# Will this change to a Trainium2 kernel pass its check?

The kernel runs 3 model parts in a row (gemma1b, dsv2, olmo1) on the 8 cores of one Trainium2 chip. It is written with Tile and Bass and kept as a source tree under src/, which a build step joins into one file. The check builds it, runs it in the instruction-level simulator with the race detector on, and compares the outputs with a reference. The source before the change passes.

## The change

~~~diff
--- a/src/common/leave.py
+++ b/src/common/leave.py
@@ -1,10 +1,10 @@
 from src.common.arena import half
-def rows(nc, s, banks, ident, src, tokens, tiles, out, first=()):
+def rows(nc, s, banks, ident, src, tokens, tiles, out, first=(), each=8):
     pe, act, dve = s.pe, s.act, s.dve
     for line, count in first:
         nc.tensor.wait_ge(line.sem, count)
-    for g, at in enumerate(range(0, tiles, 8)):
-        n = min(8, tiles - at)
+    for g, at in enumerate(range(0, tiles, each)):
+        n = min(each, tiles - at)
         for k in range(n):
             last = nc.tensor.transpose(half(banks[g])[:tokens, 128 * k : 128 * k + 128], src(at + k), ident[:, :])
         full = pe.up(last)
--- a/src/dsv2/output.py
+++ b/src/dsv2/output.py
@@ -3,9 +3,9 @@
 from src.dsv2.config import OWN, SPLIT
 HALF = 128 * SPLIT
 def rows(env, m, half, every, place):
-    c, bank, nat = env.c, env.banks[2 + half], (m.nat0, m.nat1)[half]
-    with env.lanes.section("dsv2.rows", [m.y1t, c.ident, nat, bank]) as s:
-        leave.rows(env.nc, s, [bank], c.ident, lambda k: m.y1t[:, SPLIT * half + k, :], OWN, SPLIT, nat)
+    c, banks, nat = env.c, env.banks[2:4], (m.nat0, m.nat1)[half]
+    with env.lanes.section("dsv2.rows", [m.y1t, c.ident, nat, *banks]) as s:
+        leave.rows(env.nc, s, banks, c.ident, lambda k: m.y1t[:, SPLIT * half + k, :], OWN, SPLIT, nat, each=SPLIT // 2)
     env.nc.scalar.dma_start(place(every[half])(0), nat[:OWN, :])
 def buffers(env):
     return [env.nc.dram_tensor(f"y1_all{half}", [8 * OWN, HALF], BF16) for half in range(2)]
--- a/src/olmo1/plan.py
+++ b/src/olmo1/plan.py
@@ -14,6 +14,7 @@
     "rs": (A + 20704, [128, 8], F32),
     "h": (A + 20512, [128, 16, 6], BF16),
     "hall": (A + 13280, [128, 8, 16, 6], BF16),
+    "hp": (A + 17504, [128, 16, 48], BF16),
     "qk": (A + 14816, [128, 192], BF16),
     "turned": (A + 15200, [128, 192], F32),
     "qr": (A + 15968, [128, 192], BF16),
--- a/src/olmo1/token.py
+++ b/src/olmo1/token.py
@@ -2,15 +2,16 @@
 from src.olmo1.config import HEADS, PAIRS, SEQS, TILES
 def run(env, m):
     nc, lanes, c, b = env.nc, env.lanes, env.c, env.banks
-    uses = [m.hall, m.wq, m.wk, m.wv, m.qk, m.turned, m.qr, m.vt, m.prod, c.turn64, c.gain, *b[:3]]
+    uses = [m.hall, m.hp, m.wq, m.wk, m.wv, m.qk, m.turned, m.qr, m.vt, m.prod, c.turn64, c.gain, *b[:3]]
     with lanes.section("olmo.token", uses) as s:
         pe, act, dve = s.pe, s.act, s.dve
+        nc.tensor.wait_ge(dve.sem, dve.up(nc.vector.tensor_copy(m.hp[:].rearrange("p n (c t) -> p c n t", c=8), m.hall[:])))
         for i, w in enumerate((m.wq, m.wk, m.wv)):
             bank = b[0] if i < 2 else b[1]
             for h in range(HEADS):
                 at = PAIRS * (i % 2) + SEQS * h
                 for k in range(TILES):
-                    last = nc.tensor.matmul(bank[:, at : at + SEQS], w[:, k, 128 * h : 128 * h + 128], m.hall[:, :, k, :], start=k == 0, stop=k == TILES - 1)
+                    last = nc.tensor.matmul(bank[:, at : at + SEQS], w[:, k, 128 * h : 128 * h + 128], m.hp[:, k, :], start=k == 0, stop=k == TILES - 1)
             if i:
                 full = pe.up(last)
             if i == 1:
--- a/src/schedule.py
+++ b/src/schedule.py
@@ -113,7 +113,7 @@
         r.gather(3, d.y0a[:, FOLDED:, :])
         d_latent.run(env, d)
         r.gather(4, d.lat[:])
-        stream.sent(env.lanes, [g.pause])
+        stream.sent(env.lanes)
         stream.gate()
         stream.run([load] for load in lifts[1:3])
         nc.scalar.preload_act_table_set(GELU)
@@ -147,7 +147,7 @@
         d_attn_out.run(env, d, True)
         r.gather(4, d.h2b0[:])
         r.gather(5, d.h2b1[:])
-        stream.sent(env.lanes, [g.pause, g.pause, g.pause])
+        stream.sent(env.lanes, [g.pause, g.pause])
         env.nc.scalar.preload_act_table_set(SILU)
         d_ffn.lift(env, d)
 def dsv2_ffn(env, d, g, o):
@@ -155,7 +155,7 @@
     stream.gate()
     stream.run(d_layer.lower_loads(env, d))
     more = o_layer.loads(env, o)
-    stream.run((more["k"][:2], more["k"][2:]))
+    stream.run((more["k"][:1], more["k"][1:2]))
     env.nc.scalar.preload_act_table_set(LOG_EXP)
     g_fold.start(env, g, True)
     d_ffn.pack_more(env, d)
@@ -176,7 +176,7 @@
         env.stream.run((more["qkv"][:1], more["qkv"][1:]))
         g_output.own(env, g, y0)
         r.to_rank0(6, g.nat[:48, :], g_output.place(y0))
-        d_ffn.lift_piece(env, d, 3, 6)
+        d_ffn.lift_piece(env, d, 3, 5)
         nc.scalar.preload_act_table_set(LOG_EXP)
         d_fold.first(env, d)
         o_cache.run(env, o, 0)
@@ -185,15 +185,19 @@
         o_entry.finish(env, o)
         r.gather(1, o.h[:])
         r.scatter(5, d.y1t[:, :, 0:6].rearrange("p (s n) t -> p s n t", s=8))
-        env.stream.sent(env.lanes)
+        env.stream.sent(env.lanes, [g.pause, g.pause])
         env.stream.gate()
-        env.stream.run((more["v"], more["wo"]))
+        env.stream.run((more["k"][2:], more["v"], more["wo"]))
         o_scores.prepare(env, o)
+        nc.scalar.preload_act_table_set(SILU)
+        d_ffn.lift_piece(env, d, 5, 6)
+        nc.scalar.preload_act_table_set(LOG_EXP)
+        d_ffn.lower_piece(env, d, 0, 4)
+        o_token.run(env, o)
+        d_ffn.lower_piece(env, d, 4, 9)
+        r.scatter(3, d.partb0[:])
         o_cache.run(env, o, 2)
         o_cache.run(env, o, 3)
-        d_ffn.lower_piece(env, d, 0, 9)
-        o_token.run(env, o)
-        r.scatter(3, d.partb0[:])
         d_ffn.lower_piece(env, d, 9, 14, o_scores.products(env, o, each=4))
         o_scores.weights(env, o)
         d_ffn.lower_piece(env, d, 14, 16)
~~~

## Review

The diff adds the tile hp to src/olmo1/plan.py at A + 17504 with shape [128, 16, 48] in BF16, which is 1536 bytes for each partition. Which tiles in this plan overlap the range from A + 17504 to A + 19040?

~~~text
$ cat -n src/olmo1/plan.py | sed -n '1,70p'
1	from src.common.arena import BF16, F32, WEIGHT as W, WORK as A
2	TABLE = {
3	    **{f"k{i}": (W + 71424 + 6144 * i, [128, 24, 128], BF16) for i in range(4)},
4	    "v": (W + 46848, [128, 96, 128], BF16),
5	    "wq": (W + 96000, [128, 16, 256], BF16),
6	    "wk": (W + 104192, [128, 16, 256], BF16),
7	    "wv": (W + 138752, [128, 16, 256], BF16),
8	    "wo0": (W + 112384, [128, 8, 256], BF16),
9	    "wo1": (W + 146944, [128, 8, 256], BF16),
10	    "mean": (A + 3264, [128, 6], F32),
11	    "cen": (A + 2496, [128, 16, 6], F32),
12	    "cg": (A + 2880, [128, 16, 6], F32),
13	    "sq": (A + 20320, [128, 16, 6], BF16),
14	    "rs": (A + 20704, [128, 8], F32),
15	    "h": (A + 20512, [128, 16, 6], BF16),
16	    "hall": (A + 13280, [128, 8, 16, 6], BF16),
17	    "qk": (A + 14816, [128, 192], BF16),
18	    "turned": (A + 15200, [128, 192], F32),
19	    "qr": (A + 15968, [128, 192], BF16),
20	    "vt": (A + 16352, [128, 96], F32),
21	    "prod": (A + 16736, [128, 96], F32),
22	    "s": (A + 17120, [128, 96], F32),
23	    "st": (A + 17504, [128, 16], F32),
24	    "p": (A + 17568, [128, 128], BF16),
25	    "inv": (A + 17824, [128, 96], F32),
26	    "ps": (A + 11520, [128, 128], BF16),
27	    "pt": (A + 11776, [128, 2, 96], BF16),
28	    "new": (A + 18528, [128, 128], F32),
29	    "t": (A + 19040, [128, 96], F32),
30	    "mix": (A + 19424, [128, 2, 48], BF16),
31	    "mixall": (A + 52256, [128, 8, 2, 48], BF16),
32	    "res": (A + 30400, [128, 8, 2, 6], BF16),
33	    "yt": (A + 30592, [128, 96], BF16),
34	    "rows": (A + 7424, [128, 1792], BF16),
35	    "y": (A + 31296, [128, 256], BF16),
36	}
~~~

The plan shows hp, A + 17504 to A + 19040, sharing bytes with st, p, inv and new; k0 to k3 lie from W + 71424 to W + 96000. From the diff's hunks in src/schedule.py: which sections and loads run between the moved stream, lift, token and cache calls?

~~~text
$ cat -n src/schedule.py | sed -n '142,221p'
142	        g_ffn.lower_piece(env, g, 0, 4)
143	        d_attn_out.run(env, d, False)
144	        r.gather(3, d.h2a[:])
145	        g_ffn.lower_piece(env, g, 4, 9)
146	        r.scatter(6, g.partb[:])
147	        d_attn_out.run(env, d, True)
148	        r.gather(4, d.h2b0[:])
149	        r.gather(5, d.h2b1[:])
150	        stream.sent(env.lanes, [g.pause, g.pause, g.pause])
151	        env.nc.scalar.preload_act_table_set(SILU)
152	        d_ffn.lift(env, d)
153	def dsv2_ffn(env, d, g, o):
154	    stream = env.stream
155	    stream.gate()
156	    stream.run(d_layer.lower_loads(env, d))
157	    more = o_layer.loads(env, o)
158	    stream.run((more["k"][:2], more["k"][2:]))
159	    env.nc.scalar.preload_act_table_set(LOG_EXP)
160	    g_fold.start(env, g, True)
161	    d_ffn.pack_more(env, d)
162	    g_fold.finish(env, g, True, env.c.y0t)
163	    env.nc.scalar.preload_act_table_set(SILU)
164	    d_ffn.lift_piece(env, d, 0, 3, split=SPLIT)
165	    d_ffn.lower(env, d)
166	    g_output.rows(env, g)
167	def tail(env, g, d, o, outs):
168	    nc, tc = env.nc, env.tc
169	    y0, y1 = g_output.buffer(env), d_output.buffers(env)
170	    into = [d.sumsa[:], o.hall[:], o.mixall[:], d.sumsb0[:], d.sumsb1[:], o.res[:], y0[:], y1[0][:], y1[1][:], o.rows[:]]
171	    with Round(tc, into) as r:
172	        r.scatter(0, d.parta[:])
173	        env.stream.sent(env.lanes)
174	        env.stream.gate()
175	        more = o_layer.loads(env, o)
176	        env.stream.run((more["qkv"][:1], more["qkv"][1:]))
177	        g_output.own(env, g, y0)
178	        r.to_rank0(6, g.nat[:48, :], g_output.place(y0))
179	        d_ffn.lift_piece(env, d, 3, 6)
180	        nc.scalar.preload_act_table_set(LOG_EXP)
181	        d_fold.first(env, d)
182	        o_cache.run(env, o, 0)
183	        o_entry.start(env, o, d.y1t)
184	        o_cache.run(env, o, 1)
185	        o_entry.finish(env, o)
186	        r.gather(1, o.h[:])
187	        r.scatter(5, d.y1t[:, :, 0:6].rearrange("p (s n) t -> p s n t", s=8))
188	        env.stream.sent(env.lanes)
189	        env.stream.gate()
190	        env.stream.run((more["v"], more["wo"]))
191	        o_scores.prepare(env, o)
192	        o_cache.run(env, o, 2)
193	        o_cache.run(env, o, 3)
194	        d_ffn.lower_piece(env, d, 0, 9)
195	        o_token.run(env, o)
196	        r.scatter(3, d.partb0[:])
197	        d_ffn.lower_piece(env, d, 9, 14, o_scores.products(env, o, each=4))
198	        o_scores.weights(env, o)
199	        d_ffn.lower_piece(env, d, 14, 16)
200	        r.scatter(4, d.partb1[:])
201	        o_scores.flip(env, o)
202	        o_mix.run(env, o)
203	        r.gather(2, o.mix[:])
204	        on_rank0(tc, lambda: g_output.store(env, y0, outs[0], after=r.last_send()))
205	        d_fold.second(env, d, 0)
206	        d_output.rows(env, d, 0, y1, g_output.place)
207	        r.to_rank0(7, d.nat0[:32, :], g_output.place(y1[0]))
208	        on_rank0(tc, lambda: d_output.store(env, y1, 0, outs[1]))
209	        d_fold.second(env, d, 1)
210	        d_output.rows(env, d, 1, y1, g_output.place)
211	        r.to_rank0(8, d.nat1[:32, :], g_output.place(y1[1]))
212	        o_output.project(env, o)
213	        r.to_rank0(9, o.y[:48, :], o_output.place(o.rows))
214	        on_rank0(tc, lambda: (o_output.store_own(env, o, outs[2]), d_output.store(env, y1, 1, outs[1]), o_output.store(env, o, outs[2])))
~~~

The schedule shows k loaded in dsv2_ffn and v with wo after the second gate in tail; the diff changes the arguments of sent and run. How does the stream class that owns sent, gate and run order its queues?

~~~text
$ grep -rnE '^|pause' src/common/stream.py
1:class Stream:
2:    DEPTH = 8
3:    def __init__(self, tc):
4:        self.tc, self.turn = tc, 0
5:        self.sems = [tc.alloc_semaphore(f"stream{i}") for i in range(self.DEPTH)]
6:        self.left, self.ticks, self.need = tc.alloc_semaphore("left"), 0, 0
7:    def sent(self, lanes, pause=()):
8:        with lanes.section("sent", list(pause[:1])) as s:
9:            s.pool.up(self.tc.nc.gpsimd.nop())
10:            for t in pause:
11:                self.tc.nc.gpsimd.wait_ge(s.pool.sem, s.pool.n)
12:                s.pool.up(self.tc.nc.gpsimd.memset(t[:], 0.0))
13:            self.tc.nc.gpsimd.nop().then_inc(self.left, 1)
14:        self.ticks += 1
15:    def gate(self):
16:        self.need = self.ticks
17:    def batch(self, *loads, queue=None):
18:        queue = queue or self.tc.nc.sync
19:        sem = self.sems[self.turn % self.DEPTH]
20:        loads = list(loads)
21:        tensors = list({id(load[0]): load[0] for load in loads}.values())
22:        with self.tc.tile_critical(name=f"load{self.turn}", done={(sem, 16 * len(loads)): [t[:] for t in tensors]}):
23:            if self.need:
24:                queue.wait_ge(self.left, self.need)
25:                self.need = 0
26:            for tensor, source, *dst in loads:
27:                queue.dma_start(dst[0] if dst else tensor[:], source).then_inc(sem, 16)
28:        self.turn += 1
29:    def run(self, batches):
30:        for loads in batches:
31:            self.batch(*loads)
32:def pieces(tensor, source, cuts, dst=None):
33:    dst = tensor[:] if dst is None else dst
34:    edges = [0, *cuts, source.shape[1]]
35:    return [(tensor, source[:, a:z, :], dst[:, a:z, :]) for a, z in zip(edges, edges[1:])]
~~~

The lines show sent holding a section only on pause[:1], memsetting it on gpsimd, then raising left; batch takes sems[turn % 8] and gates on left. From g.pause in the diff: where does the pause tile lie, and which calls use it?

~~~text
$ grep -rnE 'pause|stream\.(sent|gate|run|batch)|\+ (29|30|31|32|33|34|35|36|37|38|39|4[0-9]|5[0-9])[0-9]{3},|"(n|p)at[01]"|y1t"' src
src/olmo1/plan.py:4:    "v": (W + 46848, [128, 96, 128], BF16),
src/olmo1/plan.py:31:    "mixall": (A + 52256, [128, 8, 2, 48], BF16),
src/olmo1/plan.py:32:    "res": (A + 30400, [128, 8, 2, 6], BF16),
src/olmo1/plan.py:33:    "yt": (A + 30592, [128, 96], BF16),
src/olmo1/plan.py:35:    "y": (A + 31296, [128, 256], BF16),
src/gemma1b/plan.py:9:    "up0": (W + 37632, [128, 4, 864], BF16),
src/gemma1b/plan.py:10:    "up1": (W + 44544, [128, 5, 864], BF16),
src/gemma1b/plan.py:11:    "down0": (W + 53184, [128, 7, 640], BF16),
src/gemma1b/plan.py:17:    "rs": (A + 49600, [128, 48], F32),
src/gemma1b/plan.py:27:    "vt": (A + 47008, [128, 2, 384], BF16),
src/gemma1b/plan.py:28:    "v": (A + 43168, [128, 3, 256], BF16),
src/gemma1b/plan.py:33:    "pause": (W + 79744, [128, 1024], BF16),
src/gemma1b/plan.py:41:    "st": (A + 29376, [128, 16], F32),
src/gemma1b/plan.py:42:    "mix": (A + 29440, [128, 2, 192], BF16),
src/gemma1b/plan.py:45:    "ysums0": (A + 49792, [128, 8, 5, 24], BF16),
src/gemma1b/plan.py:46:    "ysums1": (A + 51712, [128, 8, 4, 24], BF16),
src/gemma1b/plan.py:47:    "t": (A + 30208, [128, 9, 48], F32),
src/gemma1b/plan.py:48:    "h20": (A + 31936, [128, 5, 32], BF16),
src/gemma1b/plan.py:49:    "h21": (A + 32256, [128, 4, 32], BF16),
src/gemma1b/plan.py:50:    "h2c": (A + 32512, [128, 9, 16], BF16),
src/gemma1b/plan.py:51:    "x1": (A + 45280, [128, 9, 32], F32),
src/gemma1b/plan.py:53:    "hall0": (A + 32800, [128, 8, 5, 32], BF16),
src/gemma1b/plan.py:54:    "hall1": (A + 35360, [128, 8, 4, 32], BF16),
src/gemma1b/plan.py:55:    "hallc": (A + 37408, [128, 8, 9, 16], BF16),
src/gemma1b/plan.py:58:    "hidb": (A + 52096, [128, 7, 128], BF16),
src/gemma1b/plan.py:64:    "sumsb": (A + 49792, [128, 8, 9, 16], BF16),
src/schedule.py:57:        stream.batch(*loads, queue=nc.scalar)
src/schedule.py:59:    stream.run(([rows[0]], setup.own_angles(env.ins, t, pid), [wv], [rows[1]], [wq], setup.query_angles(env.ins, env.c, t, pid)))
src/schedule.py:67:        stream.sent(env.lanes)
src/schedule.py:68:        stream.gate()
src/schedule.py:70:        stream.run(([wo], [lifts[0]], [lifts[1]]))
src/schedule.py:80:        stream.sent(env.lanes)
src/schedule.py:81:        stream.gate()
src/schedule.py:82:        stream.batch(lifts[2])
src/schedule.py:86:        stream.sent(env.lanes, [g.pause])
src/schedule.py:91:    stream.gate()
src/schedule.py:94:    stream.run(([more["w_kv"]], down0, down1, [more["w_q"]], [more["w_lift"]], more["w_o"]))
src/schedule.py:106:        stream.sent(env.lanes)
src/schedule.py:107:        stream.gate()
src/schedule.py:108:        stream.batch(lifts[0])
(80 lines in all)
~~~

The pause tile is at W + 79744, 2048 bytes long, so it lies inside k1, W + 77568 to W + 83712; the diff now memsets it in tail after k1 loads. Is k1 still read after o_cache.run on 1, in scores or elsewhere in src/olmo1?

~~~text
$ grep -rnE 'm\.k[0-9]?\b|"k[0-9{]|getattr|\bks\b|section\(|def |TABLE|lanes\.|o\.k|m\.(st|new|inv|p)\b' src/olmo1
src/olmo1/mix.py:4:def run(env, m):
src/olmo1/mix.py:6:    with env.lanes.section("olmo.mix", [m.v, m.pt, m.vt, m.t, m.inv, m.mix, b[4], b[5]]) as s:
src/olmo1/mix.py:14:        t = dve.up(nc.vector.tensor_copy(m.inv[:], new))
src/olmo1/mix.py:16:        t = dve.up(nc.vector.tensor_tensor(m.inv[:], m.inv[:], past, ALU.add))
src/olmo1/mix.py:18:        inv = softmax.inverse(nc, s, m.inv[:], m.inv[:], t, dve)
src/olmo1/mix.py:24:        s.free(dve, dve.up(nc.vector.tensor_tensor(m.mix[:].rearrange("p h t -> p (h t)"), m.t[:], m.inv[:], ALU.mult)), m.mix)
src/olmo1/config.py:7:def cached(pair):
src/olmo1/output.py:4:def project(env, m):
src/olmo1/output.py:6:    with lanes.section("olmo.project", [m.mixall, m.wo0, m.wo1, m.res, m.yt, m.y, c.ident, b[6], b[7]]) as s:
src/olmo1/output.py:20:def place(every):
src/olmo1/output.py:22:def store_own(env, m, out):
src/olmo1/output.py:24:def store(env, m, out):
src/olmo1/layer.py:2:def loads(env, m):
src/olmo1/layer.py:8:        "k": [(t, k[:, CHUNK // 2 * i : CHUNK // 2 * (i + 1), :], wide(t)) for i, t in enumerate((m.k0, m.k1, m.k2, m.k3))],
src/olmo1/plan.py:2:TABLE = {
src/olmo1/plan.py:3:    **{f"k{i}": (W + 71424 + 6144 * i, [128, 24, 128], BF16) for i in range(4)},
src/olmo1/cache.py:4:def run(env, m, chunk):
src/olmo1/cache.py:6:    keys = (m.k0, m.k1, m.k2, m.k3)[chunk]
src/olmo1/cache.py:7:    with env.lanes.section("olmo.cache", [keys, c.ident, *b]) as s:
src/olmo1/scores.py:5:def products(env, m, each=3):
src/olmo1/scores.py:7:    keys = (m.k0, m.k1, m.k2, m.k3)
src/olmo1/scores.py:8:    def steps(s):
src/olmo1/scores.py:25:def weights(env, m):
src/olmo1/scores.py:27:    with env.lanes.section("olmo.weights", [m.st, m.p, m.ps, m.new, b[1], b[3]]) as s:
src/olmo1/scores.py:29:        st = lambda i: m.st[:PAIRS, i : i + 1]
src/olmo1/scores.py:36:        act.up(nc.scalar.activation(m.p[:PAIRS, :], b[1][:PAIRS, :128], ACT.Exp, bias=st(2), scale=SCALE))
src/olmo1/scores.py:39:        dve.up(nc.vector.tensor_copy(m.ps[:PAIRS, HALF:], m.p[:PAIRS, :HALF]))
src/olmo1/scores.py:40:        dve.up(nc.vector.tensor_copy(m.ps[:PAIRS, :HALF], m.p[:PAIRS, HALF:]))
src/olmo1/scores.py:41:        dve.up(nc.vector.tensor_copy(m.new[:PAIRS, :], st(3).to_broadcast([PAIRS, 128])))
src/olmo1/scores.py:42:def prepare(env, m):
src/olmo1/scores.py:44:def flip(env, m):
src/olmo1/scores.py:46:    with env.lanes.section("olmo.flip", [m.p, m.ps, m.pt, m.new, c.ident, c.ident32, c.ones, b[2], b[4], b[6]]) as s:
src/olmo1/scores.py:48:        flipped = pe.up(nc.tensor.transpose(half(b[2])[:, :PAIRS], m.p[:PAIRS, :], c.ident[:PAIRS, :PAIRS]))
src/olmo1/scores.py:50:        nc.tensor.matmul(b[4][:, :PAIRS], m.new[:PAIRS, :], c.ident32[:PAIRS, :PAIRS], start=True, stop=True)
src/olmo1/token.py:3:def run(env, m):
src/olmo1/token.py:6:    with lanes.section("olmo.token", uses) as s:
src/olmo1/entry.py:4:def start(env, m, x):
src/olmo1/entry.py:6:    with env.lanes.section("olmo.centre", [x, m.mean, m.cen, m.cg, m.sq, c.ones, c.gain, bank]) as s:
src/olmo1/entry.py:19:def finish(env, m):
src/olmo1/entry.py:21:    with env.lanes.section("olmo.entry", [m.cg, m.sq, m.rs, m.h, c.ones, c.eps, bank]) as s:
~~~

The grep shows keys taken from k0 to k3 in src/olmo1/scores.py line 7 as well as in cache.py line 6, so k1 has a second user. From line 7: is k1 read by products after the pause memsets?

~~~text
$ cat -n src/olmo1/scores.py | sed -n '1,60p'
1	from concourse import mybir
2	from src.common.arena import half
3	from src.common.consts import ACT, ALU
4	from src.olmo1.config import CHUNK, HALF, PAIRS, SCALE, SEQS, cached
5	def products(env, m, each=3):
6	    nc, c, b = env.nc, env.c, env.banks
7	    keys = (m.k0, m.k1, m.k2, m.k3)
8	    def steps(s):
9	        for _ in range(12):
10	            yield
11	        nc.tensor.matmul(b[3][:PAIRS, 0:1], m.prod[:, :], c.ones32[:, :], start=True, stop=True)
12	        for pair in range(PAIRS):
13	            chunk, at = divmod(cached(pair), CHUNK)
14	            last = nc.tensor.matmul(b[0][:, pair : pair + 1], keys[chunk][:, at, :], m.qr[:, pair : pair + 1], start=True, stop=True)
15	            if pair % each == each - 1 and pair < PAIRS - 1:
16	                yield
17	        nc.vector.wait_ge(s.pe.sem, s.pe.up(last))
18	        copied = s.dve.up(nc.vector.tensor_copy(m.s[:], b[0][:, :PAIRS]))
19	        for _ in range(5):
20	            yield
21	        nc.tensor.wait_ge(s.dve.sem, copied)
22	        done = s.pe.up(nc.tensor.transpose(b[1][:PAIRS, :128], m.s[:, :], c.ident32[:, :]))
23	        s.free(s.pe, done, b[1], b[3])
24	    return (*keys, m.qr, m.s, m.prod, c.ident32, c.ones32, b[0], b[1], b[3]), steps
25	def weights(env, m):
26	    nc, b = env.nc, env.banks
27	    with env.lanes.section("olmo.weights", [m.st, m.p, m.ps, m.new, b[1], b[3]]) as s:
28	        act, dve = s.act, s.dve
29	        st = lambda i: m.st[:PAIRS, i : i + 1]
30	        a = dve.up(nc.vector.reduce_max(st(0), b[1][:PAIRS, :128], axis=mybir.AxisListType.X))
31	        nc.vector.wait_ge(dve.sem, a)
32	        a = dve.up(nc.vector.tensor_tensor(st(1), st(0), b[3][:PAIRS, 0:1], ALU.max))
33	        nc.vector.wait_ge(dve.sem, a)
34	        a = dve.up(nc.vector.tensor_scalar(st(2), st(1), -SCALE, None, ALU.mult))
35	        nc.scalar.wait_ge(dve.sem, a)
36	        act.up(nc.scalar.activation(m.p[:PAIRS, :], b[1][:PAIRS, :128], ACT.Exp, bias=st(2), scale=SCALE))
37	        e = act.up(nc.scalar.activation(st(3), b[3][:PAIRS, 0:1], ACT.Exp, bias=st(2), scale=SCALE))
38	        nc.vector.wait_ge(act.sem, e)
39	        dve.up(nc.vector.tensor_copy(m.ps[:PAIRS, HALF:], m.p[:PAIRS, :HALF]))
40	        dve.up(nc.vector.tensor_copy(m.ps[:PAIRS, :HALF], m.p[:PAIRS, HALF:]))
41	        dve.up(nc.vector.tensor_copy(m.new[:PAIRS, :], st(3).to_broadcast([PAIRS, 128])))
42	def prepare(env, m):
43	    env.nc.gpsimd.memset(m.pt[:], 0.0)
44	def flip(env, m):
45	    nc, c, b = env.nc, env.c, env.banks
46	    with env.lanes.section("olmo.flip", [m.p, m.ps, m.pt, m.new, c.ident, c.ident32, c.ones, b[2], b[4], b[6]]) as s:
47	        pe, act, dve = s.pe, s.act, s.dve
48	        flipped = pe.up(nc.tensor.transpose(half(b[2])[:, :PAIRS], m.p[:PAIRS, :], c.ident[:PAIRS, :PAIRS]))
49	        flopped = pe.up(nc.tensor.transpose(half(b[6])[:, :PAIRS], m.ps[:PAIRS, :], c.ident[:PAIRS, :PAIRS]))
50	        nc.tensor.matmul(b[4][:, :PAIRS], m.new[:PAIRS, :], c.ident32[:PAIRS, :PAIRS], start=True, stop=True)
51	        nc.vector.wait_ge(pe.sem, flipped)
52	        nc.scalar.wait_ge(pe.sem, flopped)
53	        for h in range(2):
54	            rows, cols = slice(64 * h, 64 * h + 64), slice(SEQS * h, SEQS * h + SEQS)
55	            plain = dve.up(nc.vector.tensor_copy(m.pt[rows, h, cols], half(b[2])[rows, cols]))
56	            other = act.up(nc.scalar.copy(m.pt[rows, 1 - h, cols], half(b[6])[rows, cols]))
57	        nc.tensor.wait_ge(dve.sem, plain)
58	        nc.tensor.wait_ge(act.sem, other)
59	        for j in range(2):
60	            last = nc.tensor.matmul(b[4][:, 128 : 128 + PAIRS], c.ones[:, :], m.pt[:, j, :], start=j == 0, stop=j == 1)
~~~

The grep of src/olmo1 named cache.py line 6, where a chunk of keys is chosen, and line 7, where its section opens. From that line: does run on chunk 1 write the result back into k1 or only read it?

~~~text
$ cat -n src/olmo1/cache.py | sed -n '1,40p'
1	from src.common.arena import half
2	from src.olmo1.config import CHUNK, HALF
3	BANKS = ((0, 1, 2), (3, 4, 0), (1, 2, 3), (4, 0, 1))
4	def run(env, m, chunk):
5	    nc, c, b = env.nc, env.c, [env.banks[i] for i in BANKS[chunk]]
6	    keys = (m.k0, m.k1, m.k2, m.k3)[chunk]
7	    with env.lanes.section("olmo.cache", [keys, c.ident, *b]) as s:
8	        pe, act, dve = s.pe, s.act, s.dve
9	        freed = []
10	        for g, at in enumerate(range(0, CHUNK, 8)):
11	            bank = half(b[g % len(b)])
12	            if g >= len(b):
13	                line, count = freed[g - len(b)]
14	                nc.tensor.wait_ge(line.sem, count)
15	            for i in range(8):
16	                end = nc.tensor.transpose(bank[:, 128 * i : 128 * i + 128], keys[:, at + i, :], c.ident[:, :])
17	            full = pe.up(end)
18	            order = lambda ap, names: ap.rearrange(f"p ({names} s) -> p b j h s", b=4, j=2, h=2, s=HALF)
19	            dst, got = order(keys[:, at : at + 8, :].rearrange("p n e -> p (n e)"), "b h j"), order(bank[:, :], "b j h")
20	            if (g + chunk) % 2:
21	                nc.vector.wait_ge(pe.sem, full)
22	                freed.append((dve, dve.up(nc.vector.tensor_copy(dst, got))))
23	            else:
24	                nc.scalar.wait_ge(pe.sem, full)
25	                freed.append((act, act.up(nc.scalar.copy(dst, got))))
~~~

The two files show cache.run writing the reordered keys back into k1 and scores.products line 14 reading keys[1] later. The diff's plan imports its bases from src/common/arena.py: how are these overlapping tiles made?

~~~text
$ cat -n src/common/arena.py | sed -n '1,60p'
1	from types import SimpleNamespace
2	from concourse import mybir
3	BF16, F32 = mybir.dt.bfloat16, mybir.dt.float32
4	CONST, WORK, WEIGHT, END = 0, 7616, 61696, 212800
5	class Arena:
6	    def __init__(self, nc, stack):
7	        self.nc = nc
8	        self.base = -(-nc.sbuf_base // 64) * 64
9	        self.slab = stack.enter_context(nc.sbuf_tensor("arena", [128, END // 4], F32, align_bytes=64))
10	        assert nc.sbuf_base - self.base >= END, (nc.sbuf_base, self.base)
11	        self.banks = [stack.enter_context(nc.psum_tensor(f"bank{i}", [128, 512], F32)) for i in range(8)]
12	    def lay(self, prefix, table):
13	        out = {}
14	        for name, (at, shape, dtype) in table.items():
15	            size = 2 if dtype == BF16 else 4
16	            for n in shape[1:]:
17	                size *= n
18	            assert at % 32 == 0 and at + size <= END, (prefix, name, at, size)
19	            out[name] = self.nc.alloc_sbuf_tensor_at(f"{prefix}_{name}", shape, dtype, offset=self.base + at)
20	        return SimpleNamespace(**out)
21	def half(bank):
22	    return bank[:, :].bitcast(BF16)
~~~

The line 14 read of keys[1] and the write-back in cache.py set the conflict with the pause memset in sent. For the way a conflict would surface: which lines of the libraries report a read of bytes owned by another tensor or unwritten?

~~~text
$ grep -rnE 'uninit|unwritten|another tensor|overwritten|stale|clobber|different tensor|owner' lib/concourse
(library or docs, not printed)
~~~

Arena.lay places every tile at a fixed offset in one slab and gives no lifetime. From alloc_sbuf_tensor_at in arena.py line 19: what do the pages say of tensors sharing bytes and of reading bytes last written through another tensor?

~~~text
$ grep -rnE '(read|reads|reading).{0,60}(other tensor|another tensor|another tile|not written|never written|unwritten|uninitiali[sz]ed|NaN)|alloc_sbuf_tensor_at.{0,40}|(overlap|alias).{0,50}(tensor|bytes).{0,40}(written|write|last|own)' docs
(library or docs, not printed)
~~~

The grep pointed, among others, to docs/trainium-docs/programming-models/02-tile.md lines 154, 160 and 323. From line 154: do the rules around it, such as item 5, also report a read of bytes an alias has since written?

~~~text
$ cat -n docs/trainium-docs/programming-models/02-tile.md | sed -n '148,182p'
(library or docs, not printed)
~~~

In the changed program tail's memsets follow cache.run on 1 and precede products; the lines read show no report of a bad read. From cached(pair), CHUNK in scores.py and lift_piece in the diff: which k1 slots get read, and which weight tiles share bytes with v, k2 or wo?

~~~text
$ grep -rnE '(PAIRS|CHUNK|SEQS)[A-Z, ]*=|def cached|divmod\(pair|return .*(pair|slot|head)|\(W \+' src
src/olmo1/config.py:1:WIDTH, TILES, OWN, SEQS = 2048, 16, 6, 48
src/olmo1/config.py:3:PAIRS = HEADS * SEQS
src/olmo1/config.py:4:CHUNK = 24
src/olmo1/config.py:7:def cached(pair):
src/olmo1/config.py:8:    h, col = divmod(pair, SEQS)
src/olmo1/plan.py:3:    **{f"k{i}": (W + 71424 + 6144 * i, [128, 24, 128], BF16) for i in range(4)},
src/olmo1/plan.py:4:    "v": (W + 46848, [128, 96, 128], BF16),
src/olmo1/plan.py:5:    "wq": (W + 96000, [128, 16, 256], BF16),
src/olmo1/plan.py:6:    "wk": (W + 104192, [128, 16, 256], BF16),
src/olmo1/plan.py:7:    "wv": (W + 138752, [128, 16, 256], BF16),
src/olmo1/plan.py:8:    "wo0": (W + 112384, [128, 8, 256], BF16),
src/olmo1/plan.py:9:    "wo1": (W + 146944, [128, 8, 256], BF16),
src/gemma1b/plan.py:4:    "wk1": (W + 2048, [128, 5, 256], BF16),
src/gemma1b/plan.py:5:    "wv": (W + 4608, [128, 9, 256], BF16),
src/gemma1b/plan.py:6:    "wq": (W + 9216, [128, 9, 256], BF16),
src/gemma1b/plan.py:7:    "wo": (W + 13824, [128, 2, 1152], BF16),
src/gemma1b/plan.py:8:    "gate": (W + 22080, [128, 9, 864], BF16),
src/gemma1b/plan.py:9:    "up0": (W + 37632, [128, 4, 864], BF16),
src/gemma1b/plan.py:10:    "up1": (W + 44544, [128, 5, 864], BF16),
src/gemma1b/plan.py:11:    "down0": (W + 53184, [128, 7, 640], BF16),
src/gemma1b/plan.py:12:    "down1": (W + 62144, [128, 7, 512], BF16),
src/gemma1b/plan.py:24:    "xq": (W + 69312, [128, 2, 1152], BF16),
src/gemma1b/plan.py:25:    "sqq": (W + 73920, [128, 9, 192], BF16),
src/gemma1b/plan.py:33:    "pause": (W + 79744, [128, 1024], BF16),
src/dsv2/plan.py:3:    "wkv": (W + 69312, [128, 16, 576], BF16),
src/dsv2/plan.py:4:    "wq": (W + 87744, [128, 16, 384], BF16),
src/dsv2/plan.py:5:    "wqr": (W + 100032, [128, 9, 128], BF16),
src/dsv2/plan.py:6:    "lift": (W + 104128, [128, 4, 512], BF16),
src/dsv2/plan.py:7:    "wo": (W + 108224, [128, 2, 2048], BF16),
src/dsv2/plan.py:8:    "gate0": (W + 116480, [128, 5568], BF16),
src/dsv2/plan.py:9:    "gate1": (W + 127616, [128, 5568], BF16),
src/dsv2/plan.py:11:    "up1": (W + 11136, [128, 5568], BF16),
src/dsv2/plan.py:12:    "down0": (W + 22272, [128, 6, 1024], BF16),
src/dsv2/plan.py:13:    "down1": (W + 34560, [128, 6, 1024], BF16),
src/dsv2/plan.py:17:    "yall0": (W + 138752, [128, 8, 5, 32], BF16),
src/dsv2/plan.py:18:    "yall1": (W + 141312, [128, 8, 4, 32], BF16),
src/dsv2/plan.py:19:    "sqall": (W + 143360, [128, 9, 256], BF16),
src/dsv2/plan.py:41:    "sm": (W + 146944, [128, 4, 256], F32),
src/dsv2/plan.py:43:    "p": (W + 138752, [128, 4, 256], BF16),
src/dsv2/plan.py:44:    "inv": (W + 140800, [128, 2, 256], F32),
(41 lines in all)
~~~

The grep gave CHUNK 24 and SEQS 48 but not the body of cached past line 8, so the slots of k1 are not listed one by one; its W lines put wkv and wq of dsv2 on bytes of k2. They do not show dsv2's up0. Does the check report a read of k1 bytes that belong to pause?

## Verdict

1. The change loads k0 and k1 in dsv2_ffn, and in tail calls sent with g.pause twice after o_cache.run on 1. Before, tail's sent calls had no pause tile.
2. src/gemma1b/plan.py line 33 puts pause at W + 79744, 1024 * 2 = 2048 bytes, up to W + 81792. src/olmo1/plan.py line 3 puts k1 at W + 71424 + 6144 = W + 77568, up to W + 83712. Pause lies inside k1.
3. cache.py lines 19 to 25 write the reordered keys into k1. stream.py line 12 then memsets pause. scores.py line 14 reads keys[chunk] later, and no load refills k1. In the program the memset lands between write and read. This hazard should fire.
4. Slots of k1 are 256 bytes; (79744 - 77568) / 256 = 8.5, so slots 8 to 16 are hit. products likely reads them, as 96 pairs fill 4 * 24 slots; the body of cached was not read in full.
5. hp overlaps st, p, inv and new, but after token weights writes st, p and new, and mix writes inv: closed by schedule, scores.py lines 27 to 41 and mix.py lines 14 and 16.
6. gate0 starts at W + 116480, outside v, k2 and wo0; dsv2's up0 was not printed: open. Reused stream semaphores, banks[2:4] and act tables: open, weighed lower.
7. The read takes bytes that are now pause's: bad read.

Forecast: bad read.

## The check

~~~text
tile_stack_gemma1b_dsv2_olmo1.py: 48 modules, 1986 lines
E   concourse.bass_interp.WorkerFailure: Worker process crashed during simulation: 1 (exit code 1), 2 (exit code 1), 4 (exit code 1), 5 (exit code 1), 6 (exit code 1), 7 (exit code 1), 8 (exit code 1)
E   Worker 1 raised RuntimeError: Attempt to read data for sbuf tensor timed_kernel/olmo_k1_248 (id: 161) accessed memory that's potentially conflicting with
E     - timed_kernel/gemma_pause_141 (debug: Some(OpDebugInfo(OpDebugInfoData { op_name: None, tensorizer_id: None, filename: Some("tile_stack_gemma1b_dsv2_olmo1.py"), lineno: Some(22), bass_funcname: Some("common_arena__Arena.lay"), kernel_name: Some("test_tile_stack_gemma1b_dsv2_olmo1:timed_kernel"), 
E    [len(self.mem_ids) = 209]
E   caused by RuntimeError: in instruction I-3327: OpDebugInfo(OpDebugInfoData { op_name: None, tensorizer_id: None, filename: Some("tile_stack_gemma1b_dsv2_olmo1.py"), lineno: Some(87), bass_funcname: Some("common_order__Engine.__getattr__.<locals>.call"), kernel_name: Some("test_tile_stack_gemma1b_dsv2_olmo1:timed_kernel"), 
E   (The other workers' errors are in this exception's `raised`, and on stderr.)
1 failed
~~~

## Finding the cause

Yes: the check reports a read through olmo_k1 of bytes last written through gemma_pause. The tail call is to keep its pause, so a new place for that tile is wanted; k2 starts at W + 83712 and loads after the call. Which tiles of this gemma plan reach W + 83712 to W + 85760?

~~~text
$ cat -n src/gemma1b/plan.py | sed -n '1,70p'
1	from src.common.arena import BF16, CONST, F32, WEIGHT as W, WORK as A
2	TABLE = {
3	    "wk0": (W, [128, 4, 256], BF16),
4	    "wk1": (W + 2048, [128, 5, 256], BF16),
5	    "wv": (W + 4608, [128, 9, 256], BF16),
6	    "wq": (W + 9216, [128, 9, 256], BF16),
7	    "wo": (W + 13824, [128, 2, 1152], BF16),
8	    "gate": (W + 22080, [128, 9, 864], BF16),
9	    "up0": (W + 37632, [128, 4, 864], BF16),
10	    "up1": (W + 44544, [128, 5, 864], BF16),
11	    "down0": (W + 53184, [128, 7, 640], BF16),
12	    "down1": (W + 62144, [128, 7, 512], BF16),
13	    "xo": (A, [128, 1152], BF16),
14	    "xt": (A + 2304, [128, 9, 48], F32),
15	    "sq": (A + 4032, [128, 9, 48], BF16),
16	    "xg": (A + 4896, [128, 9, 48], F32),
17	    "rs": (A + 49600, [128, 48], F32),
18	    "kprod": (A + 6624, [128, 4, 48], F32),
19	    "ksq": (A + 7392, [128, 2, 48], BF16),
20	    "krs": (A + 7584, [128, 48], F32),
21	    "kvo": (A + 7776, [128, 4, 48], BF16),
22	    "kvall": (A + 8160, [128, 8, 4, 48], BF16),
23	    "xgo": (A + 11232, [128, 9, 48], BF16),
24	    "xq": (W + 69312, [128, 2, 1152], BF16),
25	    "sqq": (W + 73920, [128, 9, 192], BF16),
26	    "xgq": (A + 20544, [128, 9, 192], BF16),
27	    "vt": (A + 47008, [128, 2, 384], BF16),
28	    "v": (A + 43168, [128, 3, 256], BF16),
29	    "qprod": (A + 15168, [128, 4, 192], F32),
30	    "qsq": (A + 18240, [128, 2, 192], BF16),
31	    "rq": (A + 19008, [128, 2], F32),
32	    "rs2": (A + 19072, [128, 48], F32),
33	    "pause": (W + 79744, [128, 1024], BF16),
34	    "qt": (A + 19776, [128, 2, 192], BF16),
35	    "sm": (A + 20544, [128, 2, 384], F32),
36	    "p": (A + 23616, [128, 2, 384], BF16),
37	    "inv": (A + 25152, [128, 192], F32),
38	    "qraw": (A + 25920, [128, 2, 192], F32),
39	    "kraw": (A + 27456, [128, 2, 48], F32),
40	    "pt": (A + 28224, [128, 3, 192], BF16),
41	    "st": (A + 29376, [128, 16], F32),
42	    "mix": (A + 29440, [128, 2, 192], BF16),
43	    "yhead0": (A + 15168, [128, 8, 5, 24], BF16),
44	    "yhead1": (A + 17088, [128, 8, 4, 24], BF16),
45	    "ysums0": (A + 49792, [128, 8, 5, 24], BF16),
46	    "ysums1": (A + 51712, [128, 8, 4, 24], BF16),
47	    "t": (A + 30208, [128, 9, 48], F32),
48	    "h20": (A + 31936, [128, 5, 32], BF16),
49	    "h21": (A + 32256, [128, 4, 32], BF16),
50	    "h2c": (A + 32512, [128, 9, 16], BF16),
51	    "x1": (A + 45280, [128, 9, 32], F32),
52	    "x1b": (CONST + 1920, [128, 9, 16], F32),
53	    "hall0": (A + 32800, [128, 8, 5, 32], BF16),
54	    "hall1": (A + 35360, [128, 8, 4, 32], BF16),
55	    "hallc": (A + 37408, [128, 8, 9, 16], BF16),
56	    "act": (A, [128, 3, 256], F32),
57	    "hida": (A + 3072, [128, 7, 256], BF16),
58	    "hidb": (A + 52096, [128, 7, 128], BF16),
59	    "parta0": (A + 6912, [128, 8, 5, 32], BF16),
60	    "parta1": (A + 9472, [128, 8, 4, 32], BF16),
61	    "partb": (A, [128, 8, 9, 16], BF16),
62	    "sumsa0": (A + 20544, [128, 8, 5, 32], BF16),
63	    "sumsa1": (A + 23104, [128, 8, 4, 32], BF16),
64	    "sumsb": (A + 49792, [128, 8, 9, 16], BF16),
65	    "fold": (A + 11520, [128, 9, 32], F32),
66	    "fsq": (A + 12672, [128, 9, 32], BF16),
67	    "nat": (A + 20736, [128, 1152], BF16),
68	}
~~~

None of the printed gemma tiles reaches W + 83712 to W + 85760; sqq ends at W + 73920 + 9 * 192 * 2 = W + 77376. The earlier grep named wkv at W + 69312 in src/dsv2/plan.py. Which tiles of that plan lie on W + 83712 to W + 85760, compared with W + 79744 to W + 81792?

~~~text
$ cat -n src/dsv2/plan.py | sed -n '1,75p'
1	from src.common.arena import BF16, CONST, F32, WEIGHT as W, WORK as A
2	TABLE = {
3	    "wkv": (W + 69312, [128, 16, 576], BF16),
4	    "wq": (W + 87744, [128, 16, 384], BF16),
5	    "wqr": (W + 100032, [128, 9, 128], BF16),
6	    "lift": (W + 104128, [128, 4, 512], BF16),
7	    "wo": (W + 108224, [128, 2, 2048], BF16),
8	    "gate0": (W + 116480, [128, 5568], BF16),
9	    "gate1": (W + 127616, [128, 5568], BF16),
10	    "up0": (W, [128, 5568], BF16),
11	    "up1": (W + 11136, [128, 5568], BF16),
12	    "down0": (W + 22272, [128, 6, 1024], BF16),
13	    "down1": (W + 34560, [128, 6, 1024], BF16),
14	    "wkr": (A + 25152, [128, 9, 128], BF16),
15	    "wtmp": (A + 39712, [128, 2, 576], F32),
16	    "y0a": (CONST + 5536, [128, 9, 32], BF16),
17	    "yall0": (W + 138752, [128, 8, 5, 32], BF16),
18	    "yall1": (W + 141312, [128, 8, 4, 32], BF16),
19	    "sqall": (W + 143360, [128, 9, 256], BF16),
20	    "rsq": (A + 53952, [128, 2], F32),
21	    "xga": (A + 13280, [128, 16, 6], F32),
22	    "xgb": (A + 13664, [128, 16, 26], F32),
23	    "sq": (A + 15328, [128, 9, 32], BF16),
24	    "sqa": (A + 15328, [128, 16, 6], BF16),
25	    "sqb": (A + 15520, [128, 16, 26], BF16),
26	    "lv": (A + 13280, [128, 4, 256], BF16),
27	    "rs": (A + 17376, [128, 32], F32),
28	    "lat": (A + 17504, [128, 5, 32], BF16),
29	    "latg": (A + 17824, [128, 4, 32], F32),
30	    "lsq": (A + 18336, [128, 4, 32], BF16),
31	    "lrs": (A + 18592, [128, 32], F32),
32	    "mixa": (A + 18720, [128, 2, 48], BF16),
33	    "mixb": (A + 18912, [128, 2, 208], BF16),
34	    "latall": (A + 29920, [128, 8, 5, 32], BF16),
35	    "q": (A + 32480, [128, 3, 256], BF16),
36	    "kn": (A + 34016, [128, 2, 256], BF16),
37	    "kr": (A + 16352, [128, 2, 256], BF16),
38	    "v": (A + 36064, [128, 2, 256], BF16),
39	    "t": (A + 47008, [128, 2, 256], F32),
40	    "kt": (A + 20736, [128, 2, 256], F32),
41	    "sm": (W + 146944, [128, 4, 256], F32),
42	    "st": (A + 53888, [128, 16], F32),
43	    "p": (W + 138752, [128, 4, 256], BF16),
44	    "inv": (W + 140800, [128, 2, 256], F32),
45	    "pt": (W + 144896, [128, 2, 2, 256], BF16),
46	    "partx": (A + 37088, [128, 8, 16, 6], BF16),
47	    "part0": (A + 38624, [128, 8, 8, 26], BF16),
48	    "part1": (A + 41952, [128, 8, 8, 26], BF16),
49	    "sumsx": (A + 22848, [128, 8, 16, 6], BF16),
50	    "sums0": (A + 24384, [128, 8, 8, 26], BF16),
51	    "sums1": (A + 27712, [128, 8, 8, 26], BF16),
52	    "x1": (A + 32480, [128, 16, 32], F32),
53	    "h2a": (A + 16352, [128, 16, 6], BF16),
54	    "h2b0": (A + 16544, [128, 8, 26], BF16),
55	    "h2b1": (A + 16960, [128, 8, 26], BF16),
56	    "hall2a": (A + 3328, [128, 8, 16, 6], BF16),
57	    "hall2b0": (A + 4864, [128, 8, 8, 26], BF16),
58	    "hall2b1": (A + 8192, [128, 8, 8, 26], BF16),
59	    "ha": (A + 17504, [128, 16, 48], BF16),
60	    "hb0": (A + 37088, [128, 8, 208], BF16),
61	    "hb1": (A + 40416, [128, 8, 208], BF16),
62	    "act": (A + 34560, [128, 3, 208], F32),
63	    "hida": (A + 19744, [128, 6, 48], BF16),
64	    "hidb": (A, [128, 6, 208], BF16),
65	    "parta": (A + 23232, [128, 8, 16, 6], BF16),
66	    "sumsa": (A + 24768, [128, 8, 16, 6], BF16),
67	    "partb0": (A + 37920, [128, 8, 8, 26], BF16),
68	    "partb1": (A + 41248, [128, 8, 8, 26], BF16),
69	    "sumsb0": (A + 44576, [128, 8, 8, 26], BF16),
70	    "sumsb1": (A + 47904, [128, 8, 8, 26], BF16),
71	    "y1t": (A + 51232, [128, 16, 32], BF16),
72	    "nat0": (A + 23232, [128, 1024], BF16),
73	    "nat1": (A + 20736, [128, 1024], BF16),
74	}
~~~

In the dsv2 plan wkv, W + 69312 to W + 87744, holds both the present range of pause and W + 83712 to W + 85760; no other W tile printed there touches either. From the earlier W grep and the sent calls: which lines of src use WEIGHT under another name, or name the pause tile?

~~~text
$ grep -rnE 'WEIGHT|pause|alloc_sbuf_tensor|sbuf_tensor\(|\.lay\(' src
src/olmo1/plan.py:1:from src.common.arena import BF16, F32, WEIGHT as W, WORK as A
src/gemma1b/plan.py:1:from src.common.arena import BF16, CONST, F32, WEIGHT as W, WORK as A
src/gemma1b/plan.py:33:    "pause": (W + 79744, [128, 1024], BF16),
src/schedule.py:39:    g = env.arena.lay("gemma", g_plan.TABLE)
src/schedule.py:40:    d = env.arena.lay("dsv2", d_plan.TABLE)
src/schedule.py:41:    o = env.arena.lay("olmo", o_plan.TABLE)
src/schedule.py:86:        stream.sent(env.lanes, [g.pause])
src/schedule.py:150:        stream.sent(env.lanes, [g.pause, g.pause])
src/schedule.py:188:        env.stream.sent(env.lanes, [g.pause, g.pause])
src/common/arena.py:4:CONST, WORK, WEIGHT, END = 0, 7616, 61696, 212800
src/common/arena.py:9:        self.slab = stack.enter_context(nc.sbuf_tensor("arena", [128, END // 4], F32, align_bytes=64))
src/common/arena.py:19:            out[name] = self.nc.alloc_sbuf_tensor_at(f"{prefix}_{name}", shape, dtype, offset=self.base + at)
src/common/stream.py:7:    def sent(self, lanes, pause=()):
src/common/stream.py:8:        with lanes.section("sent", list(pause[:1])) as s:
src/common/stream.py:10:            for t in pause:
src/common/setup.py:3:from src.common.arena import BF16, F32, WEIGHT, half
src/common/setup.py:7:AT = WEIGHT + 138752
src/common/setup.py:24:    t = arena.lay("setup", TEMPS)
src/common/env.py:11:        self.c = self.arena.lay("const", consts.TABLE)
src/dsv2/plan.py:1:from src.common.arena import BF16, CONST, F32, WEIGHT as W, WORK as A
~~~

That grep lists three sent calls with pause and WEIGHT imports in the plans and setup.py, whose AT is W + 138752, beyond k2. The diff also splits lift_piece and splits lower_piece around token: which tiles and banks do the sections of src/dsv2/ffn.py name?

~~~text
$ grep -rnE 'def |section|banks|uses|lane|split|range' src/dsv2/ffn.py
5:def prepare(env, *tensors):
8:def prepare_lower(env, m):
11:def _lift(nc, s, m, banks, tiles, hid, moving, columns, split):
13:        nc, s, banks, tiles, TILES,
16:        ACT.Silu, lambda i: m.act[:, i, :], lambda i: hid[: HIDDEN_ROWS[i], i, :], columns, split,
18:def _lower(nc, s, m, banks, outs, hid, out, ready, columns, beside=None, halves=None, sent=()):
20:        nc, s, banks, outs, 6,
23:        out, columns, lambda bank: bank.rearrange("p (c t) -> p c t", c=8), halves, beside=beside, sent=sent,
25:def lift(env, m):
26:    nc, b = env.nc, env.banks
28:    with env.lanes.section("dsv2.lift", [m.ha, m.gate0, m.gate1, m.up0, m.up1, m.act, m.hida, *b[:7]]) as s:
31:        tiles = range(len(HIDDEN_ROWS))
32:        def products(into, i, halves, w):
33:            for k in range(8 * halves.start, 8 * halves.stop):
44:        lit = m.act[:].rearrange("p a b -> p (a b)")
53:def lower(env, m):
54:    nc, b = env.nc, env.banks
55:    with env.lanes.section("dsv2.lower", [m.hida, m.down0, m.down1, m.parta, *b[:4]]) as s:
56:        _lower(nc, s, m, b[:4], range(TILES), m.hida, lambda n: m.parta[:, :, n, :], (), 8 * FIRST, sent=m.parta)
57:def pack(nc, s, m):
58:    return s.dve.up(nc.vector.tensor_copy(m.ha[:].rearrange("p n (c t) -> p c n t", c=8), m.hall2a[:]))
59:def pack_more(env, m):
61:        with env.lanes.section("dsv2.pack_more", [hall, out]) as s:
62:            s.dve.up(env.nc.vector.tensor_copy(out[:].rearrange("p n (c t) -> p c n t", c=8), hall[:]))
63:def lift_piece(env, m, first, last, split=0):
64:    nc, banks = env.nc, env.banks[:6] if split else env.banks[5 : 5 + min(3, last - first)]
65:    with env.lanes.section("dsv2.lift", [m.hb0, m.hb1, m.gate0, m.gate1, m.up0, m.up1, m.act, m.hidb, *banks]) as s:
68:        _lift(nc, s, m, banks, TILES_ROWS[first:last], m.hidb, lambda k: (m.hb0, m.hb1)[k // SPLIT][:, k % SPLIT, :], 8 * (OWN - FIRST), split)
69:def lower_piece(env, m, first, last, beside=((), lambda s: None)):
70:    nc, b = env.nc, env.banks
72:    halves = range(first // SPLIT, (last - 1) // SPLIT + 1)
73:    with env.lanes.section("dsv2.lower", [m.hidb, *(t[h] for t in (downs, parts) for h in halves), *b[5 : 5 + min(3, last - first)], *beside[0]]) as s:
74:        _lower(nc, s, m, b[5:8], range(first, last), m.hidb, lambda n: parts[n // SPLIT][:, :, n % SPLIT, :], (), 8 * (OWN - FIRST), beside[1](s), (SPLIT, *parts) if len(halves) > 1 else None, parts[1] if last == TILES else ())
~~~

The section of lift_piece in src/dsv2/ffn.py names hb0, hb1, gate, up, act and hidb, with banks[:6] if split is set and banks from 5 on otherwise; no printed line of that file names pause. Does the kernel pass with pause placed inside k2, which loads after the tail's memsets?

The message names a read through olmo_k1 of bytes last written through gemma_pause. src/gemma1b/plan.py line 33 places pause at W + 79744 to W + 81792, inside k1, W + 77568 to W + 83712. The change loads k0 and k1 in dsv2_ffn, o_cache.run on 1 reorders k1 in tail, and then src/schedule.py line 188, where the change added two g.pause entries, makes stream.py line 12 memset those bytes. The later read in src/olmo1/scores.py line 14 finds them. Before the change tail had no pause after the k loads. At W + 83712, the start of k2, the tail's memsets come before the load of k2, which stands behind the tail's gate; at the earlier calls both places lie inside wkv, W + 69312 to W + 87744.

~~~diff
--- a/src/gemma1b/plan.py
+++ b/src/gemma1b/plan.py
@@ -30,7 +30,7 @@
     "qsq": (A + 18240, [128, 2, 192], BF16),
     "rq": (A + 19008, [128, 2], F32),
     "rs2": (A + 19072, [128, 48], F32),
-    "pause": (W + 79744, [128, 1024], BF16),
+    "pause": (W + 83712, [128, 1024], BF16),
     "qt": (A + 19776, [128, 2, 192], BF16),
     "sm": (A + 20544, [128, 2, 384], F32),
     "p": (A + 23616, [128, 2, 384], BF16),
~~~

The kernel likely passes: the tail's memsets then hit only bytes of k2 before its load, and k1 keeps its reordered keys. The remaining risk is in parts not read to the end, such as the reuse of the stream semaphores and the rows change in leave.py.

~~~text
tile_stack_gemma1b_dsv2_olmo1.py: 48 modules, 1986 lines
Relative error of output 0 in the simulator: 5.159e-03
Relative error of output 1 in the simulator: 6.776e-03
Relative error of output 2 in the simulator: 7.658e-03
1 passed
~~~

## Why

In the changed kernel, dsv2_ffn loads k1, and o_cache.run on chunk 1 in tail writes its reordered keys back into that tile. The two g.pause entries added to tail's sent call (src/schedule.py line 188) then memset pause, which src/gemma1b/plan.py put at W + 79744, inside k1 (W + 77568 to W + 83712). No load refills k1 before products reads it in src/olmo1/scores.py line 14. The failing run names a read of olmo_k1 conflicting with gemma_pause, though not that line. Moving only pause to W + 83712, inside k2, made the check pass.

In all three versions pause shared bytes with a key tile: in the two that passed, its memsets preceded that tile's load in the program, while in the failing one two memsets fell between the load and the read by products.

Read before the verdict: src/olmo1/plan.py:1-70, src/schedule.py:142-221, src/olmo1/scores.py:1-60, src/olmo1/cache.py:1-40, src/common/arena.py:1-60, docs/trainium-docs/programming-models/02-tile.md:148-182.
